# Will this change to a Trainium2 kernel pass its check?

The kernel runs 3 model parts in a row (internvit, dcn, santa) on the 8 cores of one Trainium2 chip. It is written with Tile and Bass and kept as a source tree under src/, which a build step joins into one file. The check builds it, runs it in the instruction-level simulator with the race detector on, and compares the outputs with a reference. The source before the change passes.

## The change

~~~diff
--- a/src/internvit/enter.py
+++ b/src/internvit/enter.py
@@ -8,6 +8,7 @@
     pp = k.arena.pp
     with k.flows.section("vit_attention") as f:
         k.stream.issue(f, "c0")
+        k.spid = k.nc.sync.partition_id()
         turn, proj = Turn(k, f, v), Project(k, f, v)
         vbank = [pp[2][:, i, :].rearrange("p (b c) -> p b c", b=4) for i in range(2)]
         turn.block(2)
@@ -26,17 +27,17 @@
         proj.inverses([pp[2][:, i, :] for i in range(2)], pp[0][:, 0, :])
         proj.close(1, 0, kbank)
         proj.close(0, 0, qbank)
+        f.pe.wait(proj.spreadable)
+        proj.values(0, vbank[0], xa, 0)
+        proj.values(0, vbank[0], xa, 1)
         f.pe.wait(proj.done[1, 0, 1])
         proj.heads(1, 1, kbank, xb)
         proj.close(1, 1, kbank)
         turned = k.late.turn(f, turn.out[7], pp[3][:, 1, :].bitcast(BF16))
-        f.pe.wait(proj.spreadable)
-        proj.values(0, vbank[0], xa, 0)
+        proj.values(1, vbank[1], xb, 0)
         att.max_unit(f, 0, 0, [proj.done[1, 0, 0], proj.done[0, 0, 0], proj.done[1, 1, 0], proj.columns])
-        proj.values(0, vbank[0], xa, 1)
+        proj.values(1, vbank[1], xb, 1)
         att.max_unit(f, 0, 1, [turned])
-        proj.values(1, vbank[1], xb, 0)
-        proj.values(1, vbank[1], xb, 1)
         att.max_unit(f, 0, 2)
         att.max_unit(f, 0, 3)
         f.pe.wait(proj.done[0, 0, 1])
--- a/src/internvit/ln1.py
+++ b/src/internvit/ln1.py
@@ -17,34 +17,41 @@
         f.load(f.act, k.sems.early, v.gb[:, i, :], ins[cfg.N + n].rearrange("(p j) -> p j", p=P))
     for b, n in enumerate("qkv"):
         e = f.load(f.act, k.sems.early, v.brow[0:1, b, :], ins[cfg.N + "b_" + n].rearrange("(o c) -> o c", o=1))
+    issued = f.act.tick(k.nc.scalar.copy(v.lnv[:], k.c.turn[:]))
     k.nc.scalar.preload_act_table_set(LOG_EXP)
     quarter(0)
     weights = [f.load(f.sp, k.sems.w[b], v.wraw[:, b], ins[cfg.N + "w_" + n].rearrange("(p j) c -> p j c", p=P)) for b, n in enumerate("qkv")]
     for mark in weights:
         f.finish(mark, v.wraw)
+    f.sp.wait(issued)
     for i in range(1, 4):
         quarter(i)
     f.finish(k.late.load(f, f.sp, k.sems.late), v.pk1)
-    k.spid = k.nc.sync.partition_id()
-    pairs = x[0:384, :].rearrange("(n t) c -> t n c", t=2)
-    for at, n, rows in ((0, 24, pairs[1]), (24, 24, pairs[0]), (48, 16, x[384:512, :]), (64, 64, x[512:1024, :])):
-        own = f.load(f.sp, k.sems.own[1], v.xo[at : at + n, :], rows[bass.ds(k.spid * n, n), :])
-    f.finish(own, v.xo)
     return xl, e, weights
+def own_rows(k, v):
+    pairs = k.ins[cfg.N + "x"][0:384, :].rearrange("(n t) c -> t n c", t=2)
+    x = k.ins[cfg.N + "x"]
+    with k.flows.section("vit_own") as f:
+        pid = k.nc.gpsimd.partition_id()
+        for at, n, rows in ((0, 24, pairs[1]), (24, 24, pairs[0]), (48, 16, x[384:512, :]), (64, 64, x[512:1024, :])):
+            own = f.load(f.pool, k.sems.own[1], v.xo[at : at + n, :], rows[bass.ds(pid * n, n), :])
+        f.finish(own, v.xo)
 def padding(k, v):
     with k.flows.section("vit_padding") as f:
         f.finish(f.dve.tick(k.nc.vector.memset(v.srall[:], 0.0)), v.srall)
-        f.finish(f.dve.tick(k.nc.vector.memset(v.lift[:], 0.0)), v.lift)
-def statistics(k, v, prepare):
+def statistics(k, v, rows_of_bias, scale_weights):
     nc, c, pp = k.nc, k.c, k.arena.pp
     with k.flows.section("vit_statistics") as f:
         xl, e, weights = start_loads(k, f, v)
         zeroed = f.dve.tick(nc.vector.memset(v.bsel[:], 0.0))
+        f.finish(f.dve.tick(nc.vector.memset(v.lift[:], 0.0)), v.lift)
         fixed_parts(k, f, v)
         warm(k, pp[1][:, 0, :], 16)
         turn = Turn(k, f, v)
         f.pe.wait(v.loaded[0])
         turn.block(0)
+        turn.block(1)
+        warm(k, pp[1][:, 0, :], 24)
         f.dve.wait(statistics_of(k, f, v.st6, v.xl, 2, xl))
         m = aggregate(k, f, [v.mr[:, 0:2]], [v.st6[:]])
         f.act.wait(m)
@@ -52,11 +59,11 @@
         f.act.wait(m)
         nc.scalar.activation(v.mr[:, 1:2], v.lnv[:], ACT.Exp, scale=0.5)
         m = f.act.tick(nc.scalar.activation(v.mr[:, 2:3], v.lnv[:], ACT.Exp, scale=-0.5))
-        turn.block(1)
         f.dve.wait(zeroed, e)
         nc.vector.tensor_copy(v.gain[:], v.gb[:, 0, :])
         bsel = f.dve.tick(nc.vector.tensor_copy(v.bsel[:, :, 3:6], v.gb[:, 1, :].unsqueeze(2).broadcast_to([P, cfg.KB, 3])))
         f.finish(bsel, v.bsel, v.gain, v.gb, v.brow)
+        rows_of_bias(f, bsel, *weights)
         f.dve.wait(m)
         m = f.dve.tick(nc.vector.tensor_copy(v.t9[:, :, 0], v.mr[:]))
         nc.vector.tensor_copy(v.t9[:, :, 2], v.mr[:])
@@ -69,7 +76,7 @@
         m = f.dve.tick(nc.vector.tensor_copy(v.sr[0:ROWS, :], out))
         f.finish(m, v.sr, v.mr, v.t9, v.lnv, v.xl, v.st6, c.eps6, pp[2])
         f.finish(t, c.ident, c.ones, pp[1])
-        prepare(f, bsel, *weights)
+        scale_weights(f, bsel, *weights)
         for b, pair in ((0, pp[0]), (1, pp[3])):
             f.finish(turn.out[b], v.xnT, pair)
 def fixed_parts(k, f, v):
--- a/src/internvit/qkv.py
+++ b/src/internvit/qkv.py
@@ -4,18 +4,22 @@
 from src.common.types import ACT, ALU, P
 def lift_rows(k):
     return k.arena.pp[2][0:ROWS, 1, 0:384]
-def prepare(k, f, v, bsel, *weights):
+def rows_of_bias(k, f, v, bsel, *weights):
     nc, c, out = k.nc, k.c, lift_rows(k)
     f.pe.wait(bsel, *weights)
     for j in range(cfg.KB):
         nc.tensor.matmul(out, v.bsel[:, j, :], v.wraw[:, :, j, :], start=j == 0, stop=False)
     m = f.pe.tick(nc.tensor.matmul(out, c.pos[0:1, :], v.brow[0:1, :, :], start=False, stop=False))
     f.finish(m, v.wraw, v.bsel, v.brow, c.pos, k.arena.pp[2])
+def scale_weights(k, f, v, bsel, *weights):
+    nc = k.nc
     f.act.wait(bsel, *weights)
     f.dve.wait(bsel, *weights)
-    for j in range(4):
-        a = nc.scalar.activation(v.ws[:, :, j, :], v.wraw[:, :, j, :], ACT.Identity, scale=v.gain[:, j : j + 1])
-        d = nc.vector.tensor_scalar(v.ws[:, :, 4 + j, :], v.wraw[:, :, 4 + j, :], v.gain[:, 4 + j : 5 + j], None, ALU.mult)
+    for j in range(cfg.KB):
+        if j < 2:
+            a = nc.scalar.activation(v.ws[:, :, j, :], v.wraw[:, :, j, :], ACT.Identity, scale=v.gain[:, j : j + 1])
+        else:
+            d = nc.vector.tensor_scalar(v.ws[:, :, j, :], v.wraw[:, :, j, :], v.gain[:, j : j + 1], None, ALU.mult)
     for m in (f.act.tick(a), f.dve.tick(d)):
         f.finish(m, v.ws, v.wraw, v.gain)
 class Project:
--- a/src/schedule.py
+++ b/src/schedule.py
@@ -1,4 +1,5 @@
 import concourse.bass as bass
+from src.common import consts
 from src.common.types import P
 from src.dcn import cross0, cross1, finish, weights
 from src.internvit import enter, half_b, ln1, qkv
@@ -15,13 +16,15 @@
     pp, tiles = k.arena.pp, arrivals(v, m, d, s)
     att = Attend(k, v, (pp[0], pp[3]), [pp[2][:, i, :] for i in range(2)], [pp[1][:, i, :] for i in range(2)])
     ln1.padding(k, v)
+    consts.make(k)
     with k.x.line(SEMS, [t[:] for t in tiles]) as line:
         internvit(k, line, v, m, d, s, att)
         dcn(k, line, m, d, s)
         tokens(k, line, m, d, s)
 def internvit(k, line, v, m, d, s, att):
-    ln1.statistics(k, v, lambda f, *ready: qkv.prepare(k, f, v, *ready))
+    ln1.statistics(k, v, lambda f, *ready: qkv.rows_of_bias(k, f, v, *ready), lambda f, *ready: qkv.scale_weights(k, f, v, *ready))
     line.gather((v.srall[0 : ln1.ROWS], v.sr[0 : ln1.ROWS], "R p c -> S p R c"))
+    ln1.own_rows(k, v)
     enter.run(k, v, att)
     enter.to_owners(line, v.mixa, v.gotA)
     line.settle()
--- a/src/setup.py
+++ b/src/setup.py
@@ -1,5 +1,4 @@
 from types import SimpleNamespace
-from src.common import consts
 from src.common.params import Pack
 from src.dcn import config as dcn
 from src.dcn import plan as dplan
@@ -13,7 +12,6 @@
     sem, ins = k.tc.alloc_semaphore, k.ins
     some = lambda name, n: [sem(f"{name}{i}") for i in range(n)]
     k.sems = SimpleNamespace(x=some("x", 4), own=some("own", 2), w=some("w", 3), early=sem("early"), late=sem("late"), tail=sem("tail"), rows=sem("rows"))
-    consts.make(k)
     k.stream.plan(vit.loads(ins) + dcn.loads(ins) + santa.loads(ins), SLOTS)
     place, over = k.arena.place, k.arena.over_slots
     v, m, d, s = place("vit", vplan.ENTER), place("mlp", vplan.MLP), place("dcn", dplan.PLACES), place("santa", splan.PLACES)
~~~

## Review

The diff reorders the statistics section in src/internvit/ln1.py, adds to start_loads a scalar copy into lnv, and splits the preparation of the weights. What do the functions of this file do before the change, and which waits guard the tiles lnv, lift, xo and turn?

~~~text
$ cat -n src/internvit/ln1.py | sed -n '1,80p'
1	import concourse.bass as bass
2	from src.internvit import config as cfg
3	from src.common.norm import aggregate
4	from src.common.norm import statistics as statistics_of
5	from src.common.pe import warm
6	from src.common.types import ACT, LOG_EXP, P
7	ROWS = 9
8	DVE_COPIES = (3, 5)
9	def start_loads(k, f, v):
10	    ins, x, v.loaded = k.ins, k.ins[cfg.N + "x"], []
11	    def quarter(i):
12	        v.loaded.append(f.load(f.sp, k.sems.x[i], v.xs[i][:], x[256 * i : 256 * i + 256, :].rearrange("(p t) c -> p t c", t=2)))
13	        f.finish(v.loaded[i], v.xs[i])
14	    k.apid = k.nc.scalar.partition_id()
15	    xl = f.load(f.act, k.sems.own[0], v.xl[:], x[bass.ds(k.apid * P, P), :])
16	    for i, n in enumerate(("g_a", "b_a")):
17	        f.load(f.act, k.sems.early, v.gb[:, i, :], ins[cfg.N + n].rearrange("(p j) -> p j", p=P))
18	    for b, n in enumerate("qkv"):
19	        e = f.load(f.act, k.sems.early, v.brow[0:1, b, :], ins[cfg.N + "b_" + n].rearrange("(o c) -> o c", o=1))
20	    k.nc.scalar.preload_act_table_set(LOG_EXP)
21	    quarter(0)
22	    weights = [f.load(f.sp, k.sems.w[b], v.wraw[:, b], ins[cfg.N + "w_" + n].rearrange("(p j) c -> p j c", p=P)) for b, n in enumerate("qkv")]
23	    for mark in weights:
24	        f.finish(mark, v.wraw)
25	    for i in range(1, 4):
26	        quarter(i)
27	    f.finish(k.late.load(f, f.sp, k.sems.late), v.pk1)
28	    k.spid = k.nc.sync.partition_id()
29	    pairs = x[0:384, :].rearrange("(n t) c -> t n c", t=2)
30	    for at, n, rows in ((0, 24, pairs[1]), (24, 24, pairs[0]), (48, 16, x[384:512, :]), (64, 64, x[512:1024, :])):
31	        own = f.load(f.sp, k.sems.own[1], v.xo[at : at + n, :], rows[bass.ds(k.spid * n, n), :])
32	    f.finish(own, v.xo)
33	    return xl, e, weights
34	def padding(k, v):
35	    with k.flows.section("vit_padding") as f:
36	        f.finish(f.dve.tick(k.nc.vector.memset(v.srall[:], 0.0)), v.srall)
37	        f.finish(f.dve.tick(k.nc.vector.memset(v.lift[:], 0.0)), v.lift)
38	def statistics(k, v, prepare):
39	    nc, c, pp = k.nc, k.c, k.arena.pp
40	    with k.flows.section("vit_statistics") as f:
41	        xl, e, weights = start_loads(k, f, v)
42	        zeroed = f.dve.tick(nc.vector.memset(v.bsel[:], 0.0))
43	        fixed_parts(k, f, v)
44	        warm(k, pp[1][:, 0, :], 16)
45	        turn = Turn(k, f, v)
46	        f.pe.wait(v.loaded[0])
47	        turn.block(0)
48	        f.dve.wait(statistics_of(k, f, v.st6, v.xl, 2, xl))
49	        m = aggregate(k, f, [v.mr[:, 0:2]], [v.st6[:]])
50	        f.act.wait(m)
51	        m = f.act.tick(nc.scalar.activation(v.lnv[:], v.mr[:, 1:2], ACT.Ln, bias=c.eps6[:]))
52	        f.act.wait(m)
53	        nc.scalar.activation(v.mr[:, 1:2], v.lnv[:], ACT.Exp, scale=0.5)
54	        m = f.act.tick(nc.scalar.activation(v.mr[:, 2:3], v.lnv[:], ACT.Exp, scale=-0.5))
55	        turn.block(1)
56	        f.dve.wait(zeroed, e)
57	        nc.vector.tensor_copy(v.gain[:], v.gb[:, 0, :])
58	        bsel = f.dve.tick(nc.vector.tensor_copy(v.bsel[:, :, 3:6], v.gb[:, 1, :].unsqueeze(2).broadcast_to([P, cfg.KB, 3])))
59	        f.finish(bsel, v.bsel, v.gain, v.gb, v.brow)
60	        f.dve.wait(m)
61	        m = f.dve.tick(nc.vector.tensor_copy(v.t9[:, :, 0], v.mr[:]))
62	        nc.vector.tensor_copy(v.t9[:, :, 2], v.mr[:])
63	        f.dve.wait(m)
64	        m = f.dve.tick(nc.vector.tensor_sub(v.t9[:, :, 1], v.mr[:], v.t9[:, :, 0]))
65	        f.pe.wait(m)
66	        out = pp[2][0:ROWS, 0, 0:P]
67	        t = f.pe.tick(nc.tensor.matmul(out, v.t9[:].rearrange("p a b -> p (a b)"), c.ident[:], start=True, stop=True))
68	        f.dve.wait(t)
69	        m = f.dve.tick(nc.vector.tensor_copy(v.sr[0:ROWS, :], out))
70	        f.finish(m, v.sr, v.mr, v.t9, v.lnv, v.xl, v.st6, c.eps6, pp[2])
71	        f.finish(t, c.ident, c.ones, pp[1])
72	        prepare(f, bsel, *weights)
73	        for b, pair in ((0, pp[0]), (1, pp[3])):
74	            f.finish(turn.out[b], v.xnT, pair)
75	def fixed_parts(k, f, v):
76	    on_pool = ((v.va[:, 0, :, 64:128], 1.0, ()), (v.va[:, 1, :, 0:64], 1.0, (v.va,)), (v.mneg[:], 0.0, (v.mneg,)))
77	    on_dve = ((v.ka[64:128, :, :], 0.0, ()), (v.ka[64:65, :, :], 1.0, (v.ka,)), (v.qa[64:128, :, :], 0.0, (v.qa,)))
78	    for lane, parts in ((f.pool, on_pool), (f.dve, on_dve)):
79	        for part, value, tensors in parts:
80	            m = lane.tick(lane.eng.memset(part, value))
~~~

Lines 48 to 54 show the Act engine write lnv after aggregate, lines 9 to 33 show every load of start_loads, and no line there shows a wait before a read of c.turn. How does Turn.block wait for its quarter of xs and pass banks, and does turn.block(1) need loaded[1]?

~~~text
$ cat -n src/internvit/ln1.py | sed -n '80,150p'
80	            m = lane.tick(lane.eng.memset(part, value))
81	            lane.wait(m)
82	            f.finish(m, *tensors)
83	class Turn:
84	    def __init__(self, k, f, v):
85	        self.k, self.f, self.v = k, f, v
86	        self.banks = [k.arena.pp[i][:].rearrange("p b (k q) -> p (b k) q", k=4) for i in (0, 3)]
87	        self.turned, self.out = {}, {}
88	    def block(self, b):
89	        f, v, nc, k = self.f, self.v, self.k.nc, self.k
90	        i, t = b // 2, b % 2
91	        at = cfg.HALF * (i // 2) + 256 * t + P * (i % 2)
92	        bank = self.banks[b % 2]
93	        x = v.xs[i][:, t, :].rearrange("p (f j) -> p j f", j=cfg.KB)
94	        f.pe.wait(self.out.get(b - 2))
95	        for j in range(cfg.KB):
96	            ins = nc.tensor.matmul(bank[:, j, :], x[:, j, :], k.c.ident[:], start=True, stop=True)
97	        self.turned[b] = f.pe.tick(ins)
98	        lane, copy = (f.dve, nc.vector.tensor_copy) if b in DVE_COPIES else (f.act, nc.scalar.copy)
99	        lane.wait(self.turned[b])
100	        self.out[b] = lane.tick(copy(v.xnT[:, :, at : at + P], bank))
101	        if t:
102	            f.finish(self.turned[b], v.xs[i])
~~~

The diff calls f.act.tick, f.sp.wait, f.load and f.finish on flows that sections hand out. Where are tick, wait, finish and section defined, and where are consts.make, c.turn and k.c set, as the moved consts.make call needs?

~~~text
$ grep -rnE 'def (tick|wait|finish|section|load|make|place|over_slots|issue|warm|plan|turn|aggregate|statistics)\(|c\.turn|k\.c =|spid|apid|\.lift\b|\.lnv\b|consts' src
src/outputs.py:4:    eng, pid = (k.nc.scalar, k.apid) if what[0] == "2" else (k.nc.sync, k.spid)
src/internvit/norm2.py:43:    def finish(self):
src/internvit/enter.py:15:        proj.lift()
src/internvit/enter.py:61:        f.finish(att.read[0], v.srall, v.lift, k.c.invs, k.c.inv)
src/internvit/enter.py:64:        f.finish(proj.const, v.head, v.tail, k.c.rest, k.c.turn)
src/internvit/qkv.py:37:        self.const = f.dve.tick(nc.vector.scalar_tensor_tensor(v.lift[0:ROWS, :], v.head[0:ROWS, :], c.turn[0:ROWS, :], v.tail[0:ROWS, :], ALU.mult, ALU.add))
src/internvit/qkv.py:59:        m = f.pe.tick(nc.tensor.matmul(bank, v.lift[:, P * i : P * (i + 1)], self.halves[half], start=False, stop=True))
src/internvit/qkv.py:71:            ins = accumulate(self.k, bank[:, b, :], terms + [(self.rows(half, b), v.lift[:, 2 * P :])])
src/internvit/ln1.py:14:    k.apid = k.nc.scalar.partition_id()
src/internvit/ln1.py:15:    xl = f.load(f.act, k.sems.own[0], v.xl[:], x[bass.ds(k.apid * P, P), :])
src/internvit/ln1.py:28:    k.spid = k.nc.sync.partition_id()
src/internvit/ln1.py:31:        own = f.load(f.sp, k.sems.own[1], v.xo[at : at + n, :], rows[bass.ds(k.spid * n, n), :])
src/internvit/ln1.py:37:        f.finish(f.dve.tick(k.nc.vector.memset(v.lift[:], 0.0)), v.lift)
src/internvit/ln1.py:38:def statistics(k, v, prepare):
src/internvit/ln1.py:51:        m = f.act.tick(nc.scalar.activation(v.lnv[:], v.mr[:, 1:2], ACT.Ln, bias=c.eps6[:]))
src/internvit/ln1.py:53:        nc.scalar.activation(v.mr[:, 1:2], v.lnv[:], ACT.Exp, scale=0.5)
src/internvit/ln1.py:54:        m = f.act.tick(nc.scalar.activation(v.mr[:, 2:3], v.lnv[:], ACT.Exp, scale=-0.5))
src/internvit/ln1.py:70:        f.finish(m, v.sr, v.mr, v.t9, v.lnv, v.xl, v.st6, c.eps6, pp[2])
src/schedule.py:65:    own = [(s.bd[:, P * i : P * i + P], b_down[bass.ds(k.spid * P + 1024 * i, P)]) for i in range(2)]
src/dcn/cross1.py:40:    def turn(self, *free):
src/dcn/cross1.py:46:    def statistics(self):
src/dcn/cross1.py:87:        c.turn()
src/common/params.py:9:    def load(self, f, lane, sem):
src/common/params.py:15:    def turn(self, f, loaded, psum):
src/common/norm.py:3:def statistics(k, f, st, x, n, *ready):
src/common/norm.py:9:def aggregate(k, f, mv, parts):
src/common/arena.py:23:    def over_slots(self, layer, places, slot, n=1):
src/common/arena.py:27:    def place(self, layer, places, area=WORK_AT, limit=WORK_BYTES):
src/common/flow.py:7:    def tick(self, ins):
src/common/flow.py:11:    def wait(self, *marks):
src/common/flow.py:21:    def load(self, lane, sem, out, in_):
src/common/flow.py:25:    def finish(self, mark, *tensors):
src/common/flow.py:39:    def section(self, name):
src/common/stream.py:7:    def plan(self, loads, slots):
src/common/stream.py:19:    def issue(self, flow, upto, credit=None):
src/common/consts.py:16:def make(k):
src/common/consts.py:18:    k.c = c
src/common/consts.py:19:    with k.flows.section("consts") as f:
src/common/consts.py:36:        f.dve.tick(nc.vector.tensor_scalar(c.turn[:], c.rest[:], -2.0, 1.0, ALU.mult, ALU.add))
src/common/pe.py:7:def turn(k, out, src, exact=False):
(45 lines in all)
~~~

Lines 88 to 102 of ln1.py show that in block PE waits for out of two blocks before and the copying engine waits for turned[b]; block(1) uses xs[0], and PE waits for loaded[0] at line 46 before it. The grep pointed to src/common/flow.py for tick, wait, load, finish and section. What do ticks count, and do waits skip same-engine order?

~~~text
$ cat -n src/common/flow.py | sed -n '1,70p'
1	from contextlib import contextmanager
2	ENGINES = ("pe", "act", "dve", "pool", "sp")
3	SETS = 3
4	class Lane:
5	    def __init__(self, eng, sem, section):
6	        self.eng, self.sem, self.section, self.n, self.seen = eng, sem, section, 0, {}
7	    def tick(self, ins):
8	        ins.then_inc(self.sem, 1)
9	        self.n += 1
10	        return (self.sem, self.n, self.section)
11	    def wait(self, *marks):
12	        for mark in marks:
13	            if mark is not None and mark[2] == self.section and self.seen.get(id(mark[0]), 0) < mark[1]:
14	                self.seen[id(mark[0])] = mark[1]
15	                self.eng.wait_ge(mark[0], mark[1])
16	class Flow:
17	    def __init__(self, done, lanes, section):
18	        self.done, self.lanes, self.section, self.loads = done, lanes, section, {}
19	        for name, lane in lanes.items():
20	            setattr(self, name, lane)
21	    def load(self, lane, sem, out, in_):
22	        lane.eng.dma_start(out=out, in_=in_).then_inc(sem, 16)
23	        self.loads[sem] = self.loads.get(sem, 0) + 16
24	        return (sem, self.loads[sem], self.section)
25	    def finish(self, mark, *tensors):
26	        self.done.setdefault(mark[:2], []).extend(t[:] for t in tensors)
27	    def end(self, *tensors, lanes=ENGINES):
28	        for name in lanes:
29	            if self.lanes[name].n:
30	                self.finish((self.lanes[name].sem, self.lanes[name].n), *tensors)
31	class Flows:
32	    def __init__(self, tc):
33	        nc = tc.nc
34	        self.tc, self.count = tc, 0
35	        self.engines = dict(pe=nc.tensor, act=nc.scalar, dve=nc.vector, pool=nc.gpsimd, sp=nc.sync)
36	        shared = dict(pool=tc.alloc_semaphore("pool"), sp=None)
37	        self.sems = [shared | {e: tc.alloc_semaphore(f"{e}{i}") for e in ENGINES[:3]} for i in range(SETS)]
38	    @contextmanager
39	    def section(self, name):
40	        sems = self.sems[self.count % SETS]
41	        self.count += 1
42	        done = {}
43	        flow = Flow(done, {e: Lane(self.engines[e], sems[e], self.count) for e in ENGINES}, self.count)
44	        with self.tc.tile_critical(name=name, done=done):
45	            yield flow
46	            for lane in flow.lanes.values():
47	                if lane.n:
48	                    done.setdefault((lane.sem, lane.n), [])
49	            for sem, n in flow.loads.items():
50	                done.setdefault((sem, n), [])
~~~

The grep pointed to src/common/consts.py lines 16 to 36 for k.c and c.turn. Which engine writes c.turn, c.eps6, c.ident and c.ones, in which section, and what publishes them to the Act copy that the diff adds?

~~~text
$ cat -n src/common/consts.py | sed -n '1,60p'
1	from src.common.arena import CONST_AT, CONST_BYTES
2	from src.common.types import ALU, BF16, F32, P
3	PLACES = {
4	    "identf": ([P], F32, 0),
5	    "ident": ([P], BF16, 512),
6	    "ones": ([P], BF16, 768),
7	    "eps6": ([1], F32, 1024),
8	    "eps5": ([1], F32, 1056),
9	    "neg": ([9], BF16, 1088),
10	    "pos": ([9], BF16, 1120),
11	    "invs": ([P], BF16, 1152),
12	    "inv": ([1], BF16, 1408),
13	    "rest": ([1], F32, 1440),
14	    "turn": ([1], F32, 1472),
15	}
16	def make(k):
17	    c, nc = k.arena.place("const", PLACES, CONST_AT, CONST_BYTES), k.nc
18	    k.c = c
19	    with k.flows.section("consts") as f:
20	        m = f.pool.tick(nc.gpsimd.memset(c.identf[:], 1.0))
21	        f.pool.wait(m)
22	        m = f.pool.tick(nc.gpsimd.affine_select(out=c.identf[:], in_=c.identf[:], compare_op=ALU.is_equal, fill=0.0, base=0, pattern=[[-1, P]], channel_multiplier=1))
23	        f.dve.wait(m)
24	        nc.vector.tensor_copy(c.ident[:], c.identf[:])
25	        nc.vector.memset(c.ones[:], 1.0)
26	        nc.vector.memset(c.eps6[:], 1e-6)
27	        nc.vector.memset(c.eps5[:], 1e-5)
28	        for t, at, value in ((c.neg, 0, -1.0), (c.pos, 3, 1.0)):
29	            m = f.dve.tick(nc.vector.memset(t[:], 0.0))
30	            f.dve.wait(m)
31	            nc.vector.memset(t[:, at : at + 3], value)
32	        nc.vector.tensor_add(c.invs[:], c.identf[:, 6:7].broadcast_to([P, P]), c.identf[:, 7:8].broadcast_to([P, P]))
33	        nc.vector.tensor_add(c.inv[:], c.identf[:, 6:7], c.identf[:, 7:8])
34	        m = f.dve.tick(nc.vector.tensor_add(c.rest[:], c.identf[:, 2:3], c.identf[:, 5:6]))
35	        f.dve.wait(m)
36	        f.dve.tick(nc.vector.tensor_scalar(c.turn[:], c.rest[:], -2.0, 1.0, ALU.mult, ALU.add))
37	        f.end(*(getattr(c, n) for n in PLACES), lanes=("dve",))
~~~

flow.py lines 11 to 15 show that Lane.wait issues waits only for marks passed to it, and consts.py line 36 has DVE write c.turn. Hazards named: lnv written by the added Act copy and by Ln at line 51 with no Act self-wait; the shared pool count; shifted sections of three sets; k.c set later; v.lift and v.xo moved; banks of warm and turn. What do the pages say of two accesses in order on one engine?

~~~text
$ grep -rnE 'same[- ]engine|same queue|program order|in[- ]order|race detector|tile_critical|pipelin' docs
(library or docs, not printed)
~~~

Lines 36 and 37 of flow.py give pool one shared semaphore, sp none, and pe, act and dve one each in each of three sets. What in the library decides race detection on one engine, and where is tile_critical?

~~~text
$ grep -rnE 'tile_critical|race_detect|RaceDetector|race detector|same[_ -]engine|happens.before|vector.clock' lib/concourse
(library or docs, not printed)
~~~

Line 325 of docs/trainium-docs/engines/02-vector-engine.md reports stale reads, measured on trn2 in the default relaxed ordering mode, for some reads by a Vector instruction right after the Vector instruction that wrote, with no semaphore between them, and for a ScalarE accum_out used as scale. What do the pages say of write after write, and of two Act instructions on the same bytes without a semaphore?

~~~text
$ grep -rnE 'WAW|[Ww]rite[- ]after[- ]write|overlapping writes|two writes|same engine' docs
(library or docs, not printed)
~~~

The grep in the library pointed to lib/concourse/tile_rust.pyi line 849 for tile_critical. How does a section with done order its entry against earlier sections, as the moved consts and the new vit_own sections need?

~~~text
$ cat -n lib/concourse/tile_rust.pyi | sed -n '849,928p'
(library or docs, not printed)
~~~

The diff moves consts.make from src/setup.py to src/schedule.py after Attend is built and after the padding section. Does a line of src/schedule.py before the statistics section read k.c, and which calls precede that section?

~~~text
$ cat -n src/schedule.py | sed -n '1,60p'
1	import concourse.bass as bass
2	from src.common.types import P
3	from src.dcn import cross0, cross1, finish, weights
4	from src.internvit import enter, half_b, ln1, qkv
5	from src.internvit import mlp as vmlp
6	from src.internvit.attend import Attend
7	from src.outputs import store
8	from src.santa import config as santa
9	from src.santa import mlp as smlp
10	from src.santa.down import reduce
11	from src.setup import arrivals, setup
12	SEMS = 30
13	def run(k):
14	    v, m, d, s = setup(k)
15	    pp, tiles = k.arena.pp, arrivals(v, m, d, s)
16	    att = Attend(k, v, (pp[0], pp[3]), [pp[2][:, i, :] for i in range(2)], [pp[1][:, i, :] for i in range(2)])
17	    ln1.padding(k, v)
18	    with k.x.line(SEMS, [t[:] for t in tiles]) as line:
19	        internvit(k, line, v, m, d, s, att)
20	        dcn(k, line, m, d, s)
21	        tokens(k, line, m, d, s)
22	def internvit(k, line, v, m, d, s, att):
23	    ln1.statistics(k, v, lambda f, *ready: qkv.prepare(k, f, v, *ready))
24	    line.gather((v.srall[0 : ln1.ROWS], v.sr[0 : ln1.ROWS], "R p c -> S p R c"))
25	    enter.run(k, v, att)
26	    enter.to_owners(line, v.mixa, v.gotA)
27	    line.settle()
28	    half_b.run(k, v, m, att)
29	    line.to_sibling(m.hA[:, 1], m.hA[:, 0])
30	    enter.to_owners(line, v.mixb, v.gotB)
31	    vmlp.first(k, v, m, lambda f: weights.fold(k, f), lambda f: small_loads(k, f, d, s))
32	    line.to_sibling(m.hB[:, 1], m.hB[:, 0])
33	    line.settle()
34	    line.to_sibling(m.gA[:], m.sA[:])
35	    vmlp.second_up(k, m)
36	    vmlp.total_a(k, m)
37	    first, *rest = [(p.yT, getattr(m, "y0A" + p.name), "R p j q -> S p R j q") for p in d.parts]
38	    line.gather(first)
39	    line.gather(*rest)
40	def dcn(k, line, m, d, s):
41	    a, b, c = d.parts
42	    x1 = lambda p: line.gather((p.x1all, p.x1h, "R p m c -> S p R m c"))
43	    d2 = lambda p: (p.d2got, p.d2p, "R p s c -> s p R c")
44	    st = lambda p: (p.stall[0 : p.rows], p.st[0 : p.rows], "R p b c -> S p R b c")
45	    h2 = lambda p: (p.h2all, p.h2, "R p c -> S p R c")
46	    cross0.run(k, d, m)
47	    x1(a), line.swap(d2(a)), x1(c)
48	    cross1.run_a(k, d, m)
49	    line.gather(h2(a)), line.gather(st(a)), x1(b)
50	    finish.run_a(k, d, m, s)
51	    line.gather((s.st3all[0 : a.rows], d.st3[0 : a.rows], "R p b c -> S p R b c"))
52	    for i in range(2):
53	        line.gather((s.yall[:, i], d.y1T[:, i], "R p t -> S p R t"))
54	    tokens_sent = line.keep_count()
55	    line.swap(d2(b), d2(c))
56	    others = cross1.others(k, d, m, s)
57	    line.to_sibling(m.gB[:], m.sB[:])
58	    line.settle(tokens_sent)
59	    vmlp.total_b(k, m)
60	    smlp.run_up(k, s, *others)
~~~

The pages gave no line on write after write between two Act instructions, and the stub shows only the signature of tile_critical. schedule.py lines 14 to 18 show setup, arrivals, Attend and padding before statistics, with no k.c on those lines. Under which rule does an unwaited pair on one engine count as a race, in the pages on the programming models?

~~~text
$ grep -rnE '[Rr]elaxed|unwaited|same-engine|own semaphore|[Rr]ace detector|both write|done=' docs/trainium-docs/programming-models
(library or docs, not printed)
~~~

The grep pointed to docs/trainium-docs/programming-models/02-tile.md lines 118 and 147: Tile adds no waits between the instructions of a critical section's body, even on one engine, and done values count from entry, so a shared pool count is allowed. Does any page on the engines let Act start a later activation only after an earlier one has finished, so that the two lnv writes would be ordered?

~~~text
$ grep -rnE '(Scalar|ScalarE|ACT|Act|ctivation).*(race|in order|ordered|semaphore|earlier|held|finished)' docs/trainium-docs/engines
(library or docs, not printed)
~~~

The last result showed no line that orders a later Act activation behind an earlier one, though its pattern covered the pages on engines alone and the detector's own rule was not seen. The lnv pair therefore weighs most. Not opened: arena places of lift and xo, the body of warm, Attend and enter. Does the check report the two lnv writes?

## Verdict

1. The change adds an Act copy of c.turn into lnv in start_loads, ticked as issued. Its wait in the diff is f.sp.wait(issued), on SP.
2. Before, the Act activation Ln at ln1.py:51 was the first writer of lnv in that file. It waits at line 50 for the mark of aggregate; line 52 waits before lnv is read.
3. Now Ln overwrites the copy's bytes. Lane.wait (flow.py:11-15) waits only for marks passed to it, and the marks that Act's Lane.wait waits for ahead of Ln are turned[0], turned[1] (ln1.py:99) and aggregate's mark. Those PE blocks need loaded[0] (line 46), and the statistics need xl; both loads are issued before f.sp.wait(issued) can matter. So no chain read carries issued to Ln.
4. Tile adds no waits between the instructions of a critical section's body, even on one engine (02-tile.md:118). ln1.py:80-81 and consts.py:29-31 wait between overlapping writes on one engine, so the unwaited pair likely counts as a race.
5. turn.block(1) uses xs[0] and the other bank, with loaded[0] waited for: closed by lines 46 and 90-94.
6. The shared pool semaphore is closed by counting from section entry (02-tile.md:147).
7. Open: k.c read before consts.make inside unread constructors, places of xo and lift, the banks of the earlier values calls, and the rotation of section sets. They weigh less than step 3, which comes out as two unordered writes.

Forecast: data race.

## The check

~~~text
tile_stack_internvit_dcn_santa.py: 37 modules, 1710 lines
E   concourse.bass_interp.WorkerRaceCondition: Worker process crashed during simulation: 1 (exit code 1), 2 (exit code 1), 3 (exit code 1), 4 (exit code 1), 5 (exit code 1), 6 (exit code 1), 7 (exit code 1), 8 (exit code 1)
E   Worker 1 raised bass_rust.RaceCondition: Single-core race (core 0)
E   WRITE(timed_kernel/vit_lnv_142) without proper synchronization with prior op WRITE(timed_kernel/vit_lnv_142) which is Activation instruction #7, but this WRITE is only synchronized with Activation instructions through #0.
E   Prior Instruction I-315 : ACT TensorCopy wait:S[DMAHOSTGEN0_88]>=16 out=[dt.float32@timed_kernel/vit_lnv_142_set:[[1, 128], [1, 1]]] in=[dt.float32@timed_kernel/const_turn_278_set:[[1, 128], [1, 1]]]  update:S[act2]++1 layer=timed_kernel
E   Current Instruction I-413 : ACT Activation wait:S[dve2]>=7 out=[dt.float32@timed_kernel/vit_lnv_142_set:[[1, 128], [1, 1]]] in=[dt.float32@timed_kernel/vit_mr_151_set+1:[[3, 128], [1, 1]], dt.float32@timed_kernel/const_eps6_271_set:[[1, 128], [1, 1]], 1, 0] func=ActivationFunctionType.Ln  update:S[act2]++1 layer=timed_kernel
E   Prior WRITE AP: PhysicalAccessPattern(ap=[[1, 128], [1, 1]], offset=0, dtype=dt.float32, dynamic_ap_info=None, memref='timed_kernel/vit_lnv_142', memsetref='timed_kernel/vit_lnv_142_set', shape_register=None, bass_ap=None)
E   Current WRITE AP: PhysicalAccessPattern(ap=[[1, 128], [1, 1]], offset=0, dtype=dt.float32, dynamic_ap_info=None, memref='timed_kernel/vit_lnv_142', memsetref='timed_kernel/vit_lnv_142_set', shape_register=None, bass_ap=None)
E   Shadow view of prior WRITE:78
E   Shadow view of current WRITE:78
E   Prior Instruction Traceback:
E     File "test_sim_stack_internvit_dcn_santa.py", line 1161, in test_tile_stack_internvit_dcn_santa
E       _rtest()
E     File "test_sim_stack_internvit_dcn_santa.py", line 867, in test_tile_stack_internvit_dcn_santa
E       _ret = tile_stack_internvit_dcn_santa_kernel(tc, ins, outs)
E     File "src/main.py:23, in tile_stack_internvit_dcn_santa_kernel
E       schedule__run(k)
E     File "src/schedule.py:21, in schedule__run
E       schedule__internvit(k, line, v, m, d, s, att)
E     File "src/schedule.py:25, in schedule__internvit
E       internvit_ln1__statistics(k, v, lambda f, *ready: internvit_qkv__rows_of_bias(k, f, v, *ready), lambda f, *ready: internvit_qkv__scale_weights(k, f, v, *ready))
E     File "src/internvit/ln1.py:45, in internvit_ln1__statistics
E       xl, e, weights = internvit_ln1__start_loads(k, f, v)
E     File "src/internvit/ln1.py:20, in internvit_ln1__start_loads
E       issued = f.act.tick(k.nc.scalar.copy(v.lnv[:], k.c.turn[:]))
E   Current Instruction Traceback:
E     File "test_sim_stack_internvit_dcn_santa.py", line 1161, in test_tile_stack_internvit_dcn_santa
E       _rtest()
E     File "test_sim_stack_internvit_dcn_santa.py", line 867, in test_tile_stack_internvit_dcn_santa
E       _ret = tile_stack_internvit_dcn_santa_kernel(tc, ins, outs)
E     File "src/main.py:23, in tile_stack_internvit_dcn_santa_kernel
E       schedule__run(k)
E     File "src/schedule.py:21, in schedule__run
E       schedule__internvit(k, line, v, m, d, s, att)
E     File "src/schedule.py:25, in schedule__internvit
E       internvit_ln1__statistics(k, v, lambda f, *ready: internvit_qkv__rows_of_bias(k, f, v, *ready), lambda f, *ready: internvit_qkv__scale_weights(k, f, v, *ready))
E     File "src/internvit/ln1.py:58, in internvit_ln1__statistics
E       m = f.act.tick(nc.scalar.activation(v.lnv[:], v.mr[:, 1:2], common_types__ACT.Ln, bias=c.eps6[:]))
E   caused by RuntimeError: in instruction I-413: OpDebugInfo(OpDebugInfoData { op_name: None, tensorizer_id: None, filename: Some("tile_stack_internvit_dcn_santa.py"), lineno: Some(1240), bass_funcname: Some("internvit_ln1__statistics"), kernel_name: Some("test_tile_stack_internvit_dcn_santa:timed_kernel"), 
E   (The other workers' errors are in this exception's `raised`, and on stderr.)
1 failed
~~~

## Finding the cause

The run names a WRITE of vit_lnv by Act Activation I-413 unsynchronized with the earlier WRITE by Act TensorCopy I-315, with the sites at ln1.py lines 20 and 58. What stands on the Act engine between those two in the changed file, and where can a wait for issued stand?

~~~text
$ cat -n src/internvit/ln1.py | sed -n '9,82p'
9	def start_loads(k, f, v):
10	    ins, x, v.loaded = k.ins, k.ins[cfg.N + "x"], []
11	    def quarter(i):
12	        v.loaded.append(f.load(f.sp, k.sems.x[i], v.xs[i][:], x[256 * i : 256 * i + 256, :].rearrange("(p t) c -> p t c", t=2)))
13	        f.finish(v.loaded[i], v.xs[i])
14	    k.apid = k.nc.scalar.partition_id()
15	    xl = f.load(f.act, k.sems.own[0], v.xl[:], x[bass.ds(k.apid * P, P), :])
16	    for i, n in enumerate(("g_a", "b_a")):
17	        f.load(f.act, k.sems.early, v.gb[:, i, :], ins[cfg.N + n].rearrange("(p j) -> p j", p=P))
18	    for b, n in enumerate("qkv"):
19	        e = f.load(f.act, k.sems.early, v.brow[0:1, b, :], ins[cfg.N + "b_" + n].rearrange("(o c) -> o c", o=1))
20	    issued = f.act.tick(k.nc.scalar.copy(v.lnv[:], k.c.turn[:]))
21	    k.nc.scalar.preload_act_table_set(LOG_EXP)
22	    quarter(0)
23	    weights = [f.load(f.sp, k.sems.w[b], v.wraw[:, b], ins[cfg.N + "w_" + n].rearrange("(p j) c -> p j c", p=P)) for b, n in enumerate("qkv")]
24	    for mark in weights:
25	        f.finish(mark, v.wraw)
26	    f.sp.wait(issued)
27	    for i in range(1, 4):
28	        quarter(i)
29	    f.finish(k.late.load(f, f.sp, k.sems.late), v.pk1)
30	    return xl, e, weights
31	def own_rows(k, v):
32	    pairs = k.ins[cfg.N + "x"][0:384, :].rearrange("(n t) c -> t n c", t=2)
33	    x = k.ins[cfg.N + "x"]
34	    with k.flows.section("vit_own") as f:
35	        pid = k.nc.gpsimd.partition_id()
36	        for at, n, rows in ((0, 24, pairs[1]), (24, 24, pairs[0]), (48, 16, x[384:512, :]), (64, 64, x[512:1024, :])):
37	            own = f.load(f.pool, k.sems.own[1], v.xo[at : at + n, :], rows[bass.ds(pid * n, n), :])
38	        f.finish(own, v.xo)
39	def padding(k, v):
40	    with k.flows.section("vit_padding") as f:
41	        f.finish(f.dve.tick(k.nc.vector.memset(v.srall[:], 0.0)), v.srall)
42	def statistics(k, v, rows_of_bias, scale_weights):
43	    nc, c, pp = k.nc, k.c, k.arena.pp
44	    with k.flows.section("vit_statistics") as f:
45	        xl, e, weights = start_loads(k, f, v)
46	        zeroed = f.dve.tick(nc.vector.memset(v.bsel[:], 0.0))
47	        f.finish(f.dve.tick(nc.vector.memset(v.lift[:], 0.0)), v.lift)
48	        fixed_parts(k, f, v)
49	        warm(k, pp[1][:, 0, :], 16)
50	        turn = Turn(k, f, v)
51	        f.pe.wait(v.loaded[0])
52	        turn.block(0)
53	        turn.block(1)
54	        warm(k, pp[1][:, 0, :], 24)
55	        f.dve.wait(statistics_of(k, f, v.st6, v.xl, 2, xl))
56	        m = aggregate(k, f, [v.mr[:, 0:2]], [v.st6[:]])
57	        f.act.wait(m)
58	        m = f.act.tick(nc.scalar.activation(v.lnv[:], v.mr[:, 1:2], ACT.Ln, bias=c.eps6[:]))
59	        f.act.wait(m)
60	        nc.scalar.activation(v.mr[:, 1:2], v.lnv[:], ACT.Exp, scale=0.5)
61	        m = f.act.tick(nc.scalar.activation(v.mr[:, 2:3], v.lnv[:], ACT.Exp, scale=-0.5))
62	        f.dve.wait(zeroed, e)
63	        nc.vector.tensor_copy(v.gain[:], v.gb[:, 0, :])
64	        bsel = f.dve.tick(nc.vector.tensor_copy(v.bsel[:, :, 3:6], v.gb[:, 1, :].unsqueeze(2).broadcast_to([P, cfg.KB, 3])))
65	        f.finish(bsel, v.bsel, v.gain, v.gb, v.brow)
66	        rows_of_bias(f, bsel, *weights)
67	        f.dve.wait(m)
68	        m = f.dve.tick(nc.vector.tensor_copy(v.t9[:, :, 0], v.mr[:]))
69	        nc.vector.tensor_copy(v.t9[:, :, 2], v.mr[:])
70	        f.dve.wait(m)
71	        m = f.dve.tick(nc.vector.tensor_sub(v.t9[:, :, 1], v.mr[:], v.t9[:, :, 0]))
72	        f.pe.wait(m)
73	        out = pp[2][0:ROWS, 0, 0:P]
74	        t = f.pe.tick(nc.tensor.matmul(out, v.t9[:].rearrange("p a b -> p (a b)"), c.ident[:], start=True, stop=True))
75	        f.dve.wait(t)
76	        m = f.dve.tick(nc.vector.tensor_copy(v.sr[0:ROWS, :], out))
77	        f.finish(m, v.sr, v.mr, v.t9, v.lnv, v.xl, v.st6, c.eps6, pp[2])
78	        f.finish(t, c.ident, c.ones, pp[1])
79	        scale_weights(f, bsel, *weights)
80	        for b, pair in ((0, pp[0]), (1, pp[3])):
81	            f.finish(turn.out[b], v.xnT, pair)
82	def fixed_parts(k, f, v):
~~~

Does another line of src/ name lnv or issued, so that a further reader or overwriter of lnv must be ordered as well?

~~~text
$ grep -rnE 'lnv|issued' src
src/internvit/plan.py:27:    "lnv": ([1], F32, 73152),
src/internvit/ln1.py:20:    issued = f.act.tick(k.nc.scalar.copy(v.lnv[:], k.c.turn[:]))
src/internvit/ln1.py:26:    f.sp.wait(issued)
src/internvit/ln1.py:58:        m = f.act.tick(nc.scalar.activation(v.lnv[:], v.mr[:, 1:2], ACT.Ln, bias=c.eps6[:]))
src/internvit/ln1.py:60:        nc.scalar.activation(v.mr[:, 1:2], v.lnv[:], ACT.Exp, scale=0.5)
src/internvit/ln1.py:61:        m = f.act.tick(nc.scalar.activation(v.mr[:, 2:3], v.lnv[:], ACT.Exp, scale=-0.5))
src/internvit/ln1.py:77:        f.finish(m, v.sr, v.mr, v.t9, v.lnv, v.xl, v.st6, c.eps6, pp[2])
~~~

The listing shows line 26 as the wait for issued on SP, with no Act wait for it before line 58, and the grep over src/ shows lines 20 and 58 as the writers of lnv and plan.py:27 as its place. Does one Act wait for issued beside line 26, ahead of the turn copies, remove the race?

The message names two writes of vit_lnv by Act: TensorCopy I-315, traced to ln1.py:20, and Activation I-413, traced to ln1.py:58, both over 128 partitions at offset 0. I-413 waits for dve2 at 7, the mark of aggregate that line 57 waits for, and the detector says that it is synchronized with Activation instructions through #0 alone, while the copy is #7. The added line 20 ticks act2 and keeps the mark as issued, but the change waits for that mark at line 26 on SP, which holds back the later quarters and orders nothing on Act ahead of Ln. In this run the issue order of the two writes on Act did not satisfy the detector, so the first write was still unordered when Ln wrote. The added copy of line 20 set it off.

~~~diff
--- a/src/internvit/ln1.py
+++ b/src/internvit/ln1.py
@@ -24,6 +24,7 @@
     for mark in weights:
         f.finish(mark, v.wraw)
     f.sp.wait(issued)
+    f.act.wait(issued)
     for i in range(1, 4):
         quarter(i)
     f.finish(k.late.load(f, f.sp, k.sems.late), v.pk1)
~~~

The lnv race should go, since Act then waits for its own copy before Ln and the wait cannot block, the copy being ahead of it on Act. The check likely passes; a second, hidden fault in the moved sections or in the values order remains possible.

~~~text
tile_stack_internvit_dcn_santa.py: 37 modules, 1711 lines
Relative error of output 0 in the simulator: 2.665e-03
Relative error of output 1 in the simulator: 4.486e-03
Relative error of output 2 in the simulator: 5.110e-03
1 passed
~~~

## Why

In src/internvit/ln1.py the change adds an Act copy of c.turn into lnv at line 20, and Ln writes the same tile on Act at line 58. The mark issued of that copy was waited for at line 26 by SP, while Act, just before Ln, waited for aggregate's DVE mark at line 57. The failing run raised RaceCondition for these two writes, saying that Ln was synchronized with Activation instructions only through #0, whereas the copy was #7. Adding f.act.wait(issued) after line 26, with no other edit, made the check pass, which isolates the missing wait.

In these runs, two Act writes of lnv failed when SP alone waited for the first and passed when Act did too, just as Act, before and after the change, waits for Ln's tick before Exp reads lnv.

Read before the verdict: src/internvit/ln1.py:1-80, src/internvit/ln1.py:80-150, src/common/flow.py:1-70, src/common/consts.py:1-60, lib/concourse/tile_rust.pyi:849-928, src/schedule.py:1-60.
